# Will this change to a Trainium2 kernel pass its check?

The kernel runs 4 model parts in a row (eva02, gmlpl, whispd, pythia410) on the 8 cores of one Trainium2 chip. It is written with Tile and Bass and kept as a source tree under src/, which a build step joins into one file. The check builds it, runs it in the instruction-level simulator with the race detector on, and compares the outputs with a reference. The source before the change passes.

## The change

~~~diff
--- a/src/eva02/steps.py
+++ b/src/eva02/steps.py
@@ -7,7 +7,7 @@
 from src.eva02 import ffn, front, own
 def project(env, k, p):
     pairs, a = env.arena.pairs, env.arena
-    w, wb = p.w["a"], p.w["b"]
+    w = p.w["a"]
     with Section(env, "eva_front") as s:
         warm(env, s, k, 12)
         tabs = front.Tables(env, s, p, k)
@@ -18,31 +18,36 @@
         tabs.turn(ready)
         kr = front.Rotation(env, s, p, p.raw[:], p.kk[:], slice(0, c.TOKENS), a.pair(2, front.HALF), p.turnsin[0][:])
         qa = front.Rotation(env, s, p, w.raw[:], w.q[:], slice(0, 256), a.bank(3, 256), p.turnsin[1][:, :256])
-        qb = front.Rotation(env, s, p, wb.raw[:], wb.q[:], slice(256, 640), a.bank(1, 384), p.turnsin[0][:, :384])
         qa.swap(qraw, ready)
         kr.swap(raw, ready)
-        qbraw = front.queries(env, s, p, wb, 0, raw, None)
         kr.cosine(raw, tabs.done, on_pool=True)
         qa.cosine(qraw, tabs.done)
         qa.sine()
         kr.sine()
         qa.add()
         kr.add()
-        vdone = front.values(env, s, p, tabs.copied, ready)
-        qb.swap(qbraw)
-        qb.cosine(qbraw, tabs.done)
-        qb.sine(kr.done)
-        qb.add()
         s.keep(kr.done, p.raw, p.kk)
         s.keep(qa.done, w.raw, w.q)
-        s.keep(qb.done, wb.raw, wb.q)
-        s.keep(s.now("pe"), p.ht, p.wk, p.wq, p.wv, p.rot, k.ident)
-        s.keep(vdone, p.v, pairs[3], pairs[4])
-        s.keep([qb.read, qbraw], pairs[0])
+        s.keep(s.now("pe"), p.ht, p.wk, p.wq, p.rot, k.ident)
+        s.keep(raw, pairs[0])
         s.keep([qa.read, qraw], pairs[1])
         s.keep(kr.read, pairs[2])
-        s.keep(qb.done, *p.turnsin, p.cos, p.sin, p.cols.cols)
-        s.keep(vdone, p.cols.cols, p.bq8)
+        s.keep(tabs.copied, pairs[3])
+        s.keep(ready, pairs[3], pairs[4])
+        s.keep(s.now("dve"), *p.turnsin, p.cos, p.sin, p.cols.cols, p.rot, p.bq8)
+def late_projections(env, s, p, k, pipe):
+    a, wb = env.arena, p.w["b"]
+    vdone = front.values(env, s, p, None, None)
+    qbraw = front.queries(env, s, p, wb, 4, None, None)
+    qb = front.Rotation(env, s, p, wb.raw[:], wb.q[:], slice(256, 640), a.bank(5, 384), p.turnsin[0][:, :384])
+    qb.swap(qbraw)
+    qb.cosine(qbraw, None)
+    qb.sine()
+    qb.add()
+    pipe.mixed[-1], pipe.copied[-2], pipe.copied[-1], s.bank7 = vdone, qbraw, qb.read, vdone
+    s.keep(qb.done, wb.raw, wb.q, p.turnsin[0], p.cos, p.sin)
+    s.keep(s.now("pe"), p.ht, p.wq, p.wv, p.rot)
+    s.keep([vdone, qbraw], p.v, p.bq8)
 def columns(env, k, *sets):
     with Section(env, "columns") as s:
         free = None
~~~

## Review

The diff adds late_projections in src/eva02/steps.py, which sets pipe.mixed, pipe.copied and s.bank7; no hunk shown calls it. This look asks where these names, project and the values and queries functions are defined or used in src.

~~~text
$ grep -rnE 'late_projections|bank7|\.mixed|\.copied|def values|def queries|class Rotation|class Tables|steps\.project|project\(' src
src/gmlpl/pieces.py:23:        wait(nc.vector, t, s.bank7)
src/schedule.py:42:    eva.project(env, k, e)
src/common/warm.py:7:    wait(env.nc.tensor, s.bank7)
src/common/warm.py:23:            wait(self.env.nc.tensor, s.bank7)
src/common/warm.py:25:            s.bank7 = [s.bank7, t]
src/common/section.py:29:        self.lines, self.kept, self.bank7 = env.lines, {}, None
src/whispd/self_attention.py:9:def project(env, s, p, k, ready, free=None):
src/whispd/source.py:37:    def values(self, s, i):
src/whispd/steps.py:24:        got = self_attention.project(env, s, p, k, ready)
src/whispd/cross_attention.py:32:    def values(h):
src/pythia410/attention.py:54:def values(env, s, p, k, banks, ready, new_ready, free=None):
src/pythia410/load.py:7:def values(env, p, stream, after=None):
src/eva02/front.py:26:class Tables:
src/eva02/front.py:49:            self.done = self.copied = s.dve(nc.vector.tensor_copy((p.cos, p.sin)[i][:], ps))
src/eva02/front.py:104:class Rotation:
src/eva02/front.py:132:def queries(env, s, p, w, bank, free, ready):
src/eva02/front.py:141:def values(env, s, p, free, ready):
src/eva02/steps.py:8:def project(env, k, p):
src/eva02/steps.py:31:        vdone = front.values(env, s, p, tabs.copied, ready)
src/eva02/attention.py:17:        self.scored, self.top, self.expd, self.normed, self.turned, self.copied, self.valued = ({} for _ in range(7))
src/eva02/attention.py:18:        self.mixed, self.freed = {}, [None, None]
src/eva02/attention.py:56:        wait(nc.tensor, self.normed.get(u), self.copied.get(u - 2))
src/eva02/attention.py:70:        self.copied[u] = t
src/eva02/attention.py:72:    def values(self, u):
src/eva02/attention.py:76:        wait(nc.tensor, self.copied.get(u), self.mixed.get(u // 2 - 1))
src/eva02/attention.py:84:            t = self.mixed[i] = self.s.act(nc.scalar.activation(out=w.mixt[:, i * 128:(i + 1) * 128], in_=mix, func=Act.Identity, bias=p.cols("b_v")))
src/eva02/attention.py:111:        wait(nc.tensor, self.mixed.get(i), free)
~~~

The grep shows no late_projections in src before the change; pipe.mixed is read at src/eva02/attention.py:76 and 111, pipe.copied at 56 and 76. Following those lines: what does attention.py do with values, copied and mixed, and does it call anything the diff names?

~~~text
$ cat -n src/eva02/attention.py | sed -n '1,80p'
1	from concourse.mybir import AluOpType as Alu
2	from concourse.mybir import ActivationFunctionType as Act
3	from src.common.env import AX
4	from src.common.section import wait
5	from src.common.warm import warm
6	from src.eva02 import config as c
7	HALF = c.TOKENS // 2
8	class Pipeline:
9	    def __init__(self, env, p, k, wave, warmers=0):
10	        self.env, self.nc, self.p, self.k, self.w = env, env.nc, p, k, p.w[wave]
11	        self.warmers = warmers
12	        self.units = [(slot, h) for slot in c.WAVES[wave] for h in range(c.HEADS)]
13	        self.n = len(self.units)
14	        self.round, self.turn, self.pair_of = 0, 0, []
15	    def use(self, s):
16	        self.s = s
17	        self.scored, self.top, self.expd, self.normed, self.turned, self.copied, self.valued = ({} for _ in range(7))
18	        self.mixed, self.freed = {}, [None, None]
19	        return self
20	    def take(self):
21	        pair, self.turn = self.turn % 2, self.turn + 1
22	        return pair, self.freed[pair]
23	    def give(self, pair, tick):
24	        self.freed[pair] = tick
25	    def scores(self, u):
26	        slot, h = self.units[u]
27	        nc, p, rows = self.nc, self.p, slice(64 * h, 64 * h + 64)
28	        pair, free = self.take()
29	        self.pair_of.append(pair)
30	        ps = self.env.arena.pair(pair, HALF)
31	        wait(nc.tensor, free)
32	        for i in range(2):
33	            mm = nc.tensor.matmul(ps[:, i, :], lhsT=self.w.q[rows, u // 2 * 128:(u // 2 + 1) * 128], rhs=p.kk[rows, i * HALF:(i + 1) * HALF], start=True, stop=True)
34	        t = self.scored[u] = self.s.pe(mm)
35	        self.s.keep(t, self.w.q, p.kk, self.env.arena.pairs[pair])
36	    def maximum(self, u):
37	        nc, p, pair = self.nc, self.p, self.pair_of[u]
38	        wait(nc.vector, self.scored.get(u), self.expd.get(u - 2))
39	        t = self.top[u] = self.s.dve(nc.vector.tensor_reduce(out=p.neg[u % 2][:], in_=self.env.arena.pair(pair, HALF), axis=AX.XY, op=Alu.max, negate=True))
40	        self.s.keep(t, p.neg[u % 2], self.env.arena.pairs[pair])
41	    def exponential(self, u):
42	        nc, p, pair, i = self.nc, self.p, self.pair_of[u], u % 2
43	        wait(nc.scalar, self.top.get(u), self.turned.get(u - 2))
44	        t = self.expd[u] = self.s.act(nc.scalar.activation(out=p.p[i][:].rearrange("p (i n) -> p i n", i=2), in_=self.env.arena.pair(pair, HALF), func=Act.Exp, bias=p.neg[i][:], accum_out=p.sum[i][:]))
45	        self.give(pair, t)
46	        self.s.keep(t, p.neg[i], p.p[i], p.sum[i], self.env.arena.pairs[pair])
47	    def normalize(self, u):
48	        nc, p, i = self.nc, self.p, u % 2
49	        wait(nc.vector, self.expd.get(u))
50	        wait(nc.vector, self.s.dve(nc.vector.reciprocal(p.sum[i][:], p.sum[i][:])))
51	        t = self.normed[u] = self.s.dve(nc.vector.tensor_scalar(out=p.p[i][:], in0=p.p[i][:], scalar1=p.sum[i][:], scalar2=None, op0=Alu.mult))
52	        self.s.keep(t, p.p[i], p.sum[i])
53	    def transpose(self, u):
54	        nc, p = self.nc, self.p
55	        pt = self.env.arena.bank16(4 + u % 2, c.TOKENS)
56	        wait(nc.tensor, self.normed.get(u), self.copied.get(u - 2))
57	        for j in range(c.SLOTS):
58	            mm = nc.tensor.transpose(pt[:, j * 128:(j + 1) * 128], p.p[u % 2][:, j * 128:(j + 1) * 128], self.k.ident[:])
59	        t = self.turned[u] = self.s.pe(mm)
60	        self.s.keep(t, p.p[u % 2], self.k.ident, self.env.arena.pairs[2])
61	    def copy(self, u):
62	        nc, p, i = self.nc, self.p, u % 2
63	        pt = self.env.arena.bank16(4 + i, c.TOKENS)
64	        if u % 3 == 0 or self.env.fill.left:
65	            wait(nc.vector, self.turned.get(u), self.valued.get(u - 2))
66	            t = self.s.dve(nc.vector.tensor_copy(p.pt[i][:], pt))
67	        else:
68	            wait(nc.scalar, self.turned.get(u), self.valued.get(u - 2))
69	            t = self.s.act(nc.scalar.copy(p.pt[i][:], pt))
70	        self.copied[u] = t
71	        self.s.keep(t, p.pt[i], self.env.arena.pairs[2])
72	    def values(self, u):
73	        slot, h = self.units[u]
74	        nc, p, rows, w = self.nc, self.p, slice(64 * h, 64 * h + 64), self.w
75	        mix = self.env.arena.bank(6, 128)
76	        wait(nc.tensor, self.copied.get(u), self.mixed.get(u // 2 - 1))
77	        for j in range(c.SLOTS):
78	            mm = nc.tensor.matmul(mix[rows, :], lhsT=p.v[:, j, rows], rhs=p.pt[u % 2][:, j * 128:(j + 1) * 128], start=j == 0, stop=j == c.SLOTS - 1)
79	        t = self.valued[u] = self.s.pe(mm)
80	        self.s.keep(t, p.v, p.pt[u % 2], self.env.arena.pairs[3])
~~~

The same grep shows src/eva02/attention.py:84 setting mixed from the scalar engine and 111 waiting on it before a further step. This look asks how the remaining lines of the file drive the pipeline and whether any hook there reaches late_projections.

~~~text
$ cat -n src/eva02/attention.py | sed -n '81,150p'
81	        if h == 1:
82	            i = u // 2
83	            wait(nc.scalar, t)
84	            t = self.mixed[i] = self.s.act(nc.scalar.activation(out=w.mixt[:, i * 128:(i + 1) * 128], in_=mix, func=Act.Identity, bias=p.cols("b_v")))
85	            self.s.keep(t, w.mixt, p.cols.cols, self.env.arena.pairs[3])
86	    def run(self, rounds):
87	        for _ in range(rounds):
88	            r, self.round = self.round, self.round + 1
89	            if r == 0:
90	                self.scores(0)
91	                self.maximum(0)
92	                self.exponential(0)
93	                self.scores(1)
94	                warm(self.env, self.s, self.k, 8)
95	            if r + 1 < self.n:
96	                self.maximum(r + 1)
97	                self.exponential(r + 1)
98	            if r + 2 < self.n:
99	                self.scores(r + 2)
100	            self.env.fill.put(self.s) or warm(self.env, self.s, self.k, self.warmers)
101	            if r < self.n:
102	                self.normalize(r)
103	                self.transpose(r)
104	            if 0 <= r - 1 < self.n:
105	                self.copy(r - 1)
106	                self.values(r - 1)
107	    def out(self, i):
108	        nc, p, w, s = self.nc, self.p, self.w, self.s
109	        pair, free = self.take()
110	        ps = self.env.arena.pair(pair)
111	        wait(nc.tensor, self.mixed.get(i), free)
112	        for h in range(2):
113	            mm = nc.tensor.matmul(ps[:, h, :], lhsT=w.mixt[:, i * 128:(i + 1) * 128], rhs=p.wo[:, h * 512:(h + 1) * 512], start=True, stop=True)
114	        t = s.pe(mm)
115	        wait(nc.vector, t)
116	        a = s.dve(nc.vector.tensor_copy(w.part[:, i, 0:512], ps[:, 0, :]))
117	        wait(nc.scalar, t)
118	        b = s.act(nc.scalar.copy(w.part[:, i, 512:1024], ps[:, 1, :]))
119	        self.give(pair, [a, b])
120	        s.keep(t, w.mixt, p.wo)
121	        s.keep([a, b], w.part, self.env.arena.pairs[pair])
122	    def finish(self):
123	        self.run(self.n + 1 - self.round)
124	        for i in range(self.w.n):
125	            self.out(i)
~~~

Lines 86-106 of src/eva02/attention.py drive the pipeline with env.fill.put and no hook to late_projections shows there. Two hazards stand: wb.q never written before scoring reads it, and the projections landing in banks 4 to 7. Where is a Pipeline made, run and handed a section, and is any late step called by name?

~~~text
$ grep -rnE 'late|Pipeline|pipe\b|\.use\(|getattr|\.run\(|\.fill\b|hasattr|globals\(' src
src/main.py:9:    schedule.run(tc, ins, outs)
src/schedule.py:11:from src.eva02.attention import Pipeline
src/schedule.py:35:    pa, pb = Pipeline(env, e, k, "a", 2), Pipeline(env, e, k, "b", 2)
src/schedule.py:44:    Source(env, w, k, env.fill)
src/schedule.py:94:    eva.pieces(env, len(env.fill.left))
src/schedule.py:104:    EvaPieces(env, e, k, eb).down(env.fill)
src/schedule.py:112:        eva.pieces(env, len(env.fill.left))
src/schedule.py:141:    GmlpPieces(env, g, k, gb).output(env.fill)
src/schedule.py:147:        eva.pieces(env, len(env.fill.left))
src/schedule.py:166:        stream, env.fill = Stream(env), Fill(env)
src/whispd/steps.py:35:        env.fill.put(s, 2) or warm(env, s, k, 6)
src/whispd/steps.py:41:        env.fill.put(s, 1)
src/whispd/cross_attention.py:38:    env.fill.put(s, 2)
src/whispd/cross_attention.py:40:    env.fill.put(s, 1)
src/pythia410/project.py:57:    env.fill.put(s, 1) or warm(env, s, k, 4)
src/pythia410/steps.py:12:        env.fill.put(s, 2) or warm(env, s, k, 8)
src/pythia410/attention.py:41:    env.fill.put(s, 1) or warm(env, s, k, 5)
src/build.py:6:module's names by string (globals(), getattr on a module), assignments to another module's names.
src/build.py:52:            if ours and (n not in self.tree.body or getattr(n, "level", 0)):
src/build.py:85:        at = f"{path_of(self.name)}:{getattr(n, 'lineno', 0)}"
src/build.py:116:            outer = [*a.defaults, *filter(None, a.kw_defaults), *getattr(n, "decorator_list", ())]
src/build.py:117:            outer += [x for x in (*(y.annotation for y in args), getattr(n, "returns", None)) if x]
src/eva02/steps.py:56:            env.fill.put(s, n)
src/eva02/steps.py:57:def attend(env, pipe, rounds=None):
src/eva02/steps.py:59:        pipe.use(s)
src/eva02/steps.py:60:        pipe.run(rounds) if rounds else pipe.finish()
src/eva02/attention.py:8:class Pipeline:
src/eva02/attention.py:64:        if u % 3 == 0 or self.env.fill.left:
src/eva02/attention.py:100:            self.env.fill.put(self.s) or warm(self.env, self.s, self.k, self.warmers)
src/eva02/attention.py:123:        self.run(self.n + 1 - self.round)
~~~

The first grep put the call eva.project(env, k, e) at src/schedule.py:42, and the last grep shows both Pipelines made at src/schedule.py:35. This look asks what follows project in the schedule, and whether anything there reaches late_projections before scoring wave b.

~~~text
$ cat -n src/schedule.py | sed -n '20,75p'
20	from src.pythia410 import config as pc
21	from src.pythia410 import load as pload
22	from src.pythia410 import steps as pythia
23	from src.pythia410.plan import Plan as PythiaPlan
24	from src.whispd import config as wc
25	from src.whispd import enter as wenter
26	from src.whispd import load as wload
27	from src.whispd import steps as whisp
28	from src.whispd.plan import Plan as WhispPlan
29	from src.whispd.source import Source
30	ZONES = (("const", 1792), ("front", 43520), ("main", 22528), ("wave_a", 33920), ("wave_b", 44288), ("side", 58496), ("link", 8192))
31	ORDERED = {mybir.EngineType.PE, mybir.EngineType.Activation, mybir.EngineType.DVE, mybir.EngineType.Pool}
32	TO_DRAM = "R (b a) d -> S b (R a) d"
33	def program(env, k, stream, e, g, w, q):
34	    ea, eb, ga, gb = e.w["a"], e.w["b"], g.w["a"], g.w["b"]
35	    pa, pb = Pipeline(env, e, k, "a", 2), Pipeline(env, e, k, "b", 2)
36	    e.cols2.clear(env)
37	    w.cols.clear(env)
38	    eload.first(env, e, stream)
39	    wload.mask(env, w)
40	    eload.second(env, e, stream)
41	    wload.source(env, w, stream)
42	    eva.project(env, k, e)
43	    eva.columns(env, k, e.cols2, w.cols)
44	    Source(env, w, k, env.fill)
45	    eload.third(env, e, stream)
46	    gload.weights(env, g, stream)
47	    with meet(env, "a", ea.land[:]) as m:
48	        eva.attend(env, pa)
49	        m.scatter(ea.part[:], a=16)
50	    k.select(env)
51	    with meet(env, "a", ea.rows[:]) as m:
52	        eva.attend(env, pb, 3)
53	        eva.own_rows(env, k, e, "a", pb)
54	        m.gather(ea.xn[:], SPREAD, a=16)
55	    wload.attention_weights(env, w, stream, after=ea.x1)
56	    with meet(env, "b", eb.land[:]) as m:
57	        eva.attend(env, pb)
58	        m.scatter(eb.part[:], a=16)
59	    with meet(env, "a", ea.st_all[:]) as m:
60	        eva.gate(env, k, e, "a")
61	        m.gather(ea.st_rows[:], STATS)
62	    wload.ffn_weights(env, w, stream, after=ea.ht)
63	    with meet(env, "b", eb.rows[:]) as m:
64	        eva.own_rows(env, k, e, "b", 2)
65	        m.gather(eb.xn[:], SPREAD, a=16)
66	    with meet(env, "a", ea.land[:]) as m:
67	        eva.down(env, k, e, "a")
68	        m.scatter(ea.part[:], a=16)
69	    eva.gate(env, k, e, "b", [0])
70	    with meet(env, "a", ga.rows[:], env.y0[0:2]) as m:
71	        eva.finish(env, k, e, "a", 2)
72	        gmlp.norm_rows(env, g, "a", ea.out)
73	        m.gather(ga.xn[:], SPREAD, a=16)
74	        m.gather(ea.out[:], TO_DRAM, a=16)
75	    eva.gate(env, k, e, "b", [1])
~~~

The first grep put Rotation, queries and values at src/eva02/front.py:104, 132 and 141. The diff passes None for free and ready to values and queries there. This look asks which banks they write and what they wait on.

~~~text
$ cat -n src/eva02/front.py | sed -n '100,158p'
100	    raw = s.act(nc.scalar.activation(out=p.raw[:].rearrange("p (h n) -> p h n", h=2), in_=ps, func=Act.Identity, bias=p.cols("b_k")))
101	    wait(nc.vector, s.pe(mm))
102	    qraw = s.dve(nc.vector.tensor_scalar(out=w.raw[:], in0=pq, scalar1=p.cols("b_q"), scalar2=0.125, op0=Alu.add, op1=Alu.mult))
103	    return raw, qraw
104	class Rotation:
105	    def __init__(self, env, s, p, src, dst, cols, ps, tmp):
106	        self.env, self.s, self.p, self.src, self.dst, self.cols, self.ps, self.tmp = env, s, p, src, dst, cols, ps, tmp
107	        self.two = len(ps.shape) == 3
108	    def view(self, t):
109	        return t.rearrange("p (h n) -> p h n", h=2) if self.two else t
110	    def swap(self, raw, free=None):
111	        nc = self.env.nc
112	        wait(nc.tensor, raw, free)
113	        if self.two:
114	            for h in range(2):
115	                mm = nc.tensor.matmul(self.ps[:, h, :], lhsT=self.p.rot[:], rhs=self.src[:, h * HALF:(h + 1) * HALF], start=True, stop=True)
116	        else:
117	            mm = nc.tensor.matmul(self.ps, lhsT=self.p.rot[:], rhs=self.src, start=True, stop=True)
118	        self.swapped = self.s.pe(mm)
119	    def cosine(self, raw, tables, on_pool=False):
120	        nc = self.env.nc
121	        engine, mark = (nc.gpsimd, self.s.pool) if on_pool else (nc.vector, self.s.dve)
122	        wait(engine, raw, tables)
123	        self.first = mark(engine.tensor_tensor(out=self.dst, in0=self.src, in1=self.p.cos[:, self.cols], op=Alu.mult))
124	    def sine(self, before=None):
125	        nc = self.env.nc
126	        wait(nc.vector, self.swapped, before)
127	        self.read = self.s.dve(nc.vector.tensor_tensor(out=self.view(self.tmp), in0=self.ps, in1=self.view(self.p.sin[:, self.cols]), op=Alu.mult))
128	    def add(self):
129	        wait(self.env.nc.vector, self.first, self.read)
130	        self.done = self.s.dve(self.env.nc.vector.tensor_tensor(out=self.dst, in0=self.dst, in1=self.tmp, op=Alu.add))
131	        return self.done
132	def queries(env, s, p, w, bank, free, ready):
133	    nc = env.nc
134	    t0, n = w.slots[0] * 128, w.n * 128
135	    ps = env.arena.bank(bank, n)
136	    wait(nc.tensor, free, ready)
137	    for kt in range(c.KT):
138	        mm = nc.tensor.matmul(ps, lhsT=p.wq[:, kt, :], rhs=p.ht[:, kt, t0:t0 + n], start=kt == 0, stop=kt == c.KT - 1)
139	    wait(nc.scalar, s.pe(mm))
140	    return s.act(nc.scalar.activation(out=w.raw[:], in_=ps, func=Act.Identity, scale=0.125, bias=p.bq8[:]))
141	def values(env, s, p, free, ready):
142	    nc, a = env.nc, env.arena
143	    wait(nc.tensor, free, ready)
144	    for i in range(c.SLOTS):
145	        ps = a.bank(6 + i // 4, 512)[:, (i % 4) * 128:(i % 4 + 1) * 128]
146	        for kt in range(c.KT):
147	            mm = nc.tensor.matmul(ps, lhsT=p.ht[:, kt, i * 128:(i + 1) * 128], rhs=p.wv[:, kt, :], start=kt == 0, stop=kt == c.KT - 1)
148	        if i == 3:
149	            t = s.pe(mm)
150	    wait(nc.scalar, t)
151	    a1 = s.act(nc.scalar.copy(p.v[:, 0:4, :].rearrange("p i e -> p (i e)"), a.bank(6)))
152	    wait(nc.scalar, s.pe(mm))
153	    return s.act(nc.scalar.copy(p.v[:, 4, :], a.bank(7, 128)))
~~~

src/schedule.py:42-48 goes from project to attend(pa) without naming late_projections, and src/eva02/front.py:132-153 fills wb.raw and p.v. This look asks, from the attend hit at src/eva02/steps.py:57, whether attend calls the new function, and how the rest of project reads before the change.

~~~text
$ cat -n src/eva02/steps.py | sed -n '1,75p'
1	from concourse.mybir import ActivationFunctionType as Act
2	from src.common import shared_stats
3	from src.common.rows import turn_slots
4	from src.common.section import Section, wait
5	from src.common.warm import prime, warm
6	from src.eva02 import config as c
7	from src.eva02 import ffn, front, own
8	def project(env, k, p):
9	    pairs, a = env.arena.pairs, env.arena
10	    w, wb = p.w["a"], p.w["b"]
11	    with Section(env, "eva_front") as s:
12	        warm(env, s, k, 12)
13	        tabs = front.Tables(env, s, p, k)
14	        normed = front.norm(env, s, p, {4: tabs.columns})
15	        tabs.expand()
16	        ready = front.turn(env, s, p, k, normed, tabs)
17	        raw, qraw = front.keys_queries(env, s, p, w, ready)
18	        tabs.turn(ready)
19	        kr = front.Rotation(env, s, p, p.raw[:], p.kk[:], slice(0, c.TOKENS), a.pair(2, front.HALF), p.turnsin[0][:])
20	        qa = front.Rotation(env, s, p, w.raw[:], w.q[:], slice(0, 256), a.bank(3, 256), p.turnsin[1][:, :256])
21	        qb = front.Rotation(env, s, p, wb.raw[:], wb.q[:], slice(256, 640), a.bank(1, 384), p.turnsin[0][:, :384])
22	        qa.swap(qraw, ready)
23	        kr.swap(raw, ready)
24	        qbraw = front.queries(env, s, p, wb, 0, raw, None)
25	        kr.cosine(raw, tabs.done, on_pool=True)
26	        qa.cosine(qraw, tabs.done)
27	        qa.sine()
28	        kr.sine()
29	        qa.add()
30	        kr.add()
31	        vdone = front.values(env, s, p, tabs.copied, ready)
32	        qb.swap(qbraw)
33	        qb.cosine(qbraw, tabs.done)
34	        qb.sine(kr.done)
35	        qb.add()
36	        s.keep(kr.done, p.raw, p.kk)
37	        s.keep(qa.done, w.raw, w.q)
38	        s.keep(qb.done, wb.raw, wb.q)
39	        s.keep(s.now("pe"), p.ht, p.wk, p.wq, p.wv, p.rot, k.ident)
40	        s.keep(vdone, p.v, pairs[3], pairs[4])
41	        s.keep([qb.read, qbraw], pairs[0])
42	        s.keep([qa.read, qraw], pairs[1])
43	        s.keep(kr.read, pairs[2])
44	        s.keep(qb.done, *p.turnsin, p.cos, p.sin, p.cols.cols)
45	        s.keep(vdone, p.cols.cols, p.bq8)
46	def columns(env, k, *sets):
47	    with Section(env, "columns") as s:
48	        free = None
49	        for cols in sets:
50	            wait(env.nc.tensor, free)
51	            free = cols.turn(env, k.ident, s)
52	            s.keep(free, cols.cols, env.arena.pairs[3])
53	def pieces(env, n):
54	    if n:
55	        with Section(env, "pieces") as s:
56	            env.fill.put(s, n)
57	def attend(env, pipe, rounds=None):
58	    with Section(env, "eva_attend") as s:
59	        pipe.use(s)
60	        pipe.run(rounds) if rounds else pipe.finish()
61	def own_rows(env, k, p, wave, pair, idle=0):
62	    with Section(env, f"eva_own_{wave}") as s:
63	        warm(env, s, k, idle)
64	        own.after_attention(env, s, p, k, p.w[wave], pair if isinstance(pair, int) else pair.take()[0])
65	def gate(env, k, p, wave, slots=None, idle=0):
66	    w, pairs = p.w[wave], env.arena.pairs
67	    slots = range(w.n) if slots is None else slots
68	    with Section(env, f"eva_gate_{wave}") as s:
69	        warm(env, s, k, idle)
70	        ready = None
71	        if 0 in slots:
72	            ready = turn_slots(env, s, k, w.rows, w.ht, (4, 5, 6), p.cols2, "g_m", "b_m", (1, 3, 5))
73	            s.keep(ready[-3:], pairs[2], pairs[3])
74	            s.keep(ready, p.cols2.cols)
75	        prime(env, s, k, Act.Silu)
~~~

The keep calls of the diff and bank7 belong to the class at src/common/section.py:29. This look asks what keep records and what leaving a Section does to tiles.

~~~text
$ cat -n src/common/section.py | sed -n '1,80p'
1	from collections import namedtuple
2	Tick = namedtuple("Tick", "line n")
3	class Line:
4	    def __init__(self, tc, name, step=1):
5	        self.sem, self.step, self.n = tc.alloc_semaphore(name), step, 0
6	    def mark(self, inst):
7	        inst.then_inc(self.sem, self.step)
8	        self.n += self.step
9	        return Tick(self, self.n)
10	    @property
11	    def now(self):
12	        return Tick(self, self.n)
13	def flat(ticks):
14	    for t in ticks:
15	        if isinstance(t, (list, tuple)) and not isinstance(t, Tick):
16	            yield from flat(t)
17	        elif t is not None:
18	            yield t
19	def wait(engine, *ticks):
20	    top = {}
21	    for t in flat(ticks):
22	        if t.n > top.get(t.line, 0):
23	            top[t.line] = t.n
24	    for line, n in top.items():
25	        engine.wait_ge(line.sem, n)
26	class Section:
27	    def __init__(self, env, name):
28	        self.env, self.name, self.done = env, name, {}
29	        self.lines, self.kept, self.bank7 = env.lines, {}, None
30	    def __enter__(self):
31	        for line in self.lines.values():
32	            line.n = 0
33	        self.guard = self.env.tc.tile_critical(name=self.name, done=self.done)
34	        self.guard.__enter__()
35	        return self
36	    def __exit__(self, *error):
37	        if error[0] is None:
38	            for (_, line), (tensor, n) in self.kept.items():
39	                self.done.setdefault((line.sem, n), []).append(tensor[:])
40	            for line in self.lines.values():
41	                if line.n:
42	                    self.done.setdefault((line.sem, line.n), [])
43	        return self.guard.__exit__(*error)
44	    def pe(self, inst):
45	        return self.lines["pe"].mark(inst)
46	    def act(self, inst):
47	        return self.lines["act"].mark(inst)
48	    def dve(self, inst):
49	        return self.lines["dve"].mark(inst)
50	    def pool(self, inst):
51	        return self.lines["pool"].mark(inst)
52	    def now(self, name):
53	        return self.lines[name].now
54	    def keep(self, ticks, *tensors):
55	        for tick in flat([ticks]):
56	            for tensor in tensors:
57	                key = tensor.name, tick.line
58	                if tick.n > self.kept.get(key, (None, 0))[1]:
59	                    self.kept[key] = tensor, tick.n
~~~

With no caller printed for the new function, p.v and wb.q may reach their readers unwritten. This look asks where p.v, w.q and p.wv are placed in memory and what writes them in the eva02 sources.

~~~text
$ grep -rnE '\.v\b|\.q\b|\.raw\b|\.wv\b|def tile|"(v|q|raw|wv|ht|kk|bq8|turnsin)"|\bq=|\bv=' src/eva02
src/eva02/front.py:100:    raw = s.act(nc.scalar.activation(out=p.raw[:].rearrange("p (h n) -> p h n", h=2), in_=ps, func=Act.Identity, bias=p.cols("b_k")))
src/eva02/front.py:102:    qraw = s.dve(nc.vector.tensor_scalar(out=w.raw[:], in0=pq, scalar1=p.cols("b_q"), scalar2=0.125, op0=Alu.add, op1=Alu.mult))
src/eva02/front.py:140:    return s.act(nc.scalar.activation(out=w.raw[:], in_=ps, func=Act.Identity, scale=0.125, bias=p.bq8[:]))
src/eva02/front.py:147:            mm = nc.tensor.matmul(ps, lhsT=p.ht[:, kt, i * 128:(i + 1) * 128], rhs=p.wv[:, kt, :], start=kt == 0, stop=kt == c.KT - 1)
src/eva02/front.py:151:    a1 = s.act(nc.scalar.copy(p.v[:, 0:4, :].rearrange("p i e -> p (i e)"), a.bank(6)))
src/eva02/front.py:153:    return s.act(nc.scalar.copy(p.v[:, 4, :], a.bank(7, 128)))
src/eva02/plan.py:12:        self.wk, self.wq, self.wv = (t(f"e_w{n}", [128, c.KT, c.COLS]) for n in "kqv")
src/eva02/plan.py:17:        self.raw = t("e_rawk", [128, c.TOKENS])
src/eva02/plan.py:37:        self.v = t("e_v", [128, c.SLOTS, c.COLS])
src/eva02/plan.py:53:        self.raw = t(f"e_raw_{w}", [128, n * 128])
src/eva02/plan.py:54:        self.q = t(f"e_q_{w}", [128, n * 128])
src/eva02/steps.py:19:        kr = front.Rotation(env, s, p, p.raw[:], p.kk[:], slice(0, c.TOKENS), a.pair(2, front.HALF), p.turnsin[0][:])
src/eva02/steps.py:20:        qa = front.Rotation(env, s, p, w.raw[:], w.q[:], slice(0, 256), a.bank(3, 256), p.turnsin[1][:, :256])
src/eva02/steps.py:21:        qb = front.Rotation(env, s, p, wb.raw[:], wb.q[:], slice(256, 640), a.bank(1, 384), p.turnsin[0][:, :384])
src/eva02/steps.py:36:        s.keep(kr.done, p.raw, p.kk)
src/eva02/steps.py:37:        s.keep(qa.done, w.raw, w.q)
src/eva02/steps.py:38:        s.keep(qb.done, wb.raw, wb.q)
src/eva02/steps.py:39:        s.keep(s.now("pe"), p.ht, p.wk, p.wq, p.wv, p.rot, k.ident)
src/eva02/steps.py:40:        s.keep(vdone, p.v, pairs[3], pairs[4])
src/eva02/attention.py:33:            mm = nc.tensor.matmul(ps[:, i, :], lhsT=self.w.q[rows, u // 2 * 128:(u // 2 + 1) * 128], rhs=p.kk[rows, i * HALF:(i + 1) * HALF], start=True, stop=True)
src/eva02/attention.py:35:        self.s.keep(t, self.w.q, p.kk, self.env.arena.pairs[pair])
src/eva02/attention.py:78:            mm = nc.tensor.matmul(mix[rows, :], lhsT=p.v[:, j, rows], rhs=p.pt[u % 2][:, j * 128:(j + 1) * 128], start=j == 0, stop=j == c.SLOTS - 1)
src/eva02/attention.py:80:        self.s.keep(t, p.v, p.pt[u % 2], self.env.arena.pairs[3])
src/eva02/load.py:7:    w = {n: [(t, t[:], s("eva02_w_" + n).rearrange("(p k) n -> p k n", p=128))] for t, n in ((p.wk, "k"), (p.wq, "q"), (p.wv, "v"))}
src/eva02/load.py:9:    stream.load(*[[(p.x[i], p.x[i][:], x[tile * 128:(tile + 1) * 128, :])] for i, tile in enumerate(c.ORDER)], w["v"])
src/eva02/load.py:11:    stream.load(gains, w["k"], w["q"], p.cols.loads(), tables, queue="act")
~~~

The hits show p.v and wb.q placed at src/eva02/plan.py:37 and 54, with front.values at src/eva02/front.py:151-153 as the writer of p.v. attend at src/eva02/steps.py:57-60 makes no call to late_projections. How do the libraries treat a read of a tile that was never written, at build or in simulation?

~~~text
$ grep -rnE '[Uu]ninit|[Uu]nwritten|never written|not written|before (it|being|any) (is |was )?writ|read.before.write|without.*writ(e|ten)|no writer' lib/concourse
(library or docs, not printed)
~~~

src/eva02/plan.py:12, 37 and 54 build e_wv, e_v and the per-wave q through a helper t. This look asks in which zone and order they are placed.

~~~text
$ cat -n src/eva02/plan.py | sed -n '1,75p'
1	from src.common.arena import F32
2	from src.common.columns import Columns
3	from src.common.norm import NormBuffers, STATS
4	from src.eva02 import config as c
5	class Plan:
6	    def __init__(self, env, k):
7	        a, s = env.arena, env.src
8	        t = a["front"].take
9	        self.x = [t(f"e_x{i}", [128, c.D]) for i in range(c.SLOTS)]
10	        self.xn = [t(f"e_xn{i}", [128, c.D]) for i in range(c.SLOTS)]
11	        self.ht = t("e_ht", [128, c.KT, c.TOKENS])
12	        self.wk, self.wq, self.wv = (t(f"e_w{n}", [128, c.KT, c.COLS]) for n in "kqv")
13	        self.cs = t("e_cs", [128, 2, c.SLOTS, 32])
14	        self.csx = t("e_csx", [128, 2, c.SLOTS, 128])
15	        self.ga16 = t("e_ga16", [128, 2, c.KT])
16	        self.ga = t("e_ga", [128, 2, c.KT], F32)
17	        self.raw = t("e_rawk", [128, c.TOKENS])
18	        self.ln1 = [NormBuffers(a["front"], f"e_ln1_{i}", 128, c.D, k.power) for i in range(c.SLOTS)]
19	        self.turnsin = [t("e_turnsin0", [128, c.TOKENS])]
20	        a["front"].rewind()
21	        self.wgu = t("e_wgu", [128, c.KT, 2, c.FF])
22	        self.wdown = t("e_wdown", [c.FFW, c.FFK, c.D])
23	        t = a["main"].take
24	        self.brow = [None, t("e_brow1", [1, c.D])]
25	        self.bgu = t("e_bgu", [1, 2, c.FF])
26	        self.silu = [t(f"e_silu{i}", [128, c.FF]) for i in range(2)]
27	        vec = [(n, s("eva02_" + n), 128) for n in ("g_m", "b_m")] + [(n, s("eva02_" + n), c.FFW) for n in ("g_hid", "b_hid")]
28	        self.cols2 = Columns(env, a["main"], "e2", 6, vec)
29	        env.main_free = a["main"].at
30	        self.brow[0] = t("e_brow0", [1, c.D])
31	        self.cos = t("e_cos", [128, c.TOKENS])
32	        self.sin = t("e_sin", [128, c.TOKENS])
33	        self.rot = t("e_rot", [128, 128])
34	        self.turnsin.append(t("e_turnsin1", [128, 384]))
35	        self.bq8 = t("e_bq8", [128, 1], F32)
36	        self.kk = t("e_kk", [128, c.TOKENS])
37	        self.v = t("e_v", [128, c.SLOTS, c.COLS])
38	        self.neg = [t(f"e_neg{i}", [128, 1], F32) for i in range(2)]
39	        self.sum = [t(f"e_sum{i}", [128, 1], F32) for i in range(2)]
40	        self.p = [t(f"e_p{i}", [128, c.TOKENS]) for i in range(2)]
41	        self.pt = [t(f"e_pt{i}", [128, c.TOKENS]) for i in range(2)]
42	        self.wo = t("e_wo", [128, c.D])
43	        self.w = {w: Wave(env, a["wave_" + w], k, w) for w in c.WAVES}
44	        self.cols = Columns(env, a["main"], "e", 6, [(n, s("eva02_" + n), 128) for n in ("b_q", "b_k", "b_v")])
45	class Wave:
46	    def __init__(self, env, zone, k, w):
47	        t, n, own = zone.take, len(c.WAVES[w]), c.own_rows(w)
48	        self.name, self.slots, self.own, self.n = w, c.WAVES[w], own, n
49	        self.land = t(f"e_land_{w}", [128, n, c.D])
50	        self.rows = t(f"e_rows_{w}", [128, n, c.D])
51	        self.ht = t(f"e_ht2_{w}", [128, c.KT, n * 128])
52	        self.part = t(f"e_part_{w}", [128, n, c.D])
53	        self.raw = t(f"e_raw_{w}", [128, n * 128])
54	        self.q = t(f"e_q_{w}", [128, n * 128])
55	        self.mixt = t(f"e_mixt_{w}", [128, n * 128])
56	        self.xo = t(f"e_xo_{w}", [own, c.D])
57	        self.x1 = t(f"e_x1_{w}", [own, c.D], F32)
58	        self.xn = t(f"e_xn2_{w}", [own, c.D])
59	        self.ln = NormBuffers(zone, f"e_ln2_{w}", own, c.D, k.power)
60	        self.hid = t(f"e_hid_{w}", [128, n, c.FF])
61	        self.hst = t(f"e_hst_{w}", [128, n, STATS], F32)
62	        self.st_rows = t(f"e_str_{w}", [n * STATS, 128], F32)
63	        self.st_all = t(f"e_sta_{w}", [n * STATS, 8, 128], F32)
64	        self.mv = t(f"e_mv_{w}", [128, n, 2], F32)
65	        self.hidt = t(f"e_hidt_{w}", [c.FFW, c.FFK, n * 128])
66	        self.out = env.arena["link"].take(f"e_out_{w}", [own, c.D])
~~~

The ShadowMemory stub at lib/concourse/bass_interp_rust.pyi:453 and 462 lists a check, on by default, that raises when a read finds bytes that are unwritten or were last written through a different tensor. Open from the src/build.py:6 hit: does joining the source refuse an uncalled function such as late_projections?

~~~text
$ cat -n src/build.py | sed -n '1,75p'
1	"""Joins the modules under src/ into the graded kernel file: python src/build.py [output file].
2	
3	The modules import each other as usual, by full path: "from src.common.arena import place", "from src.common import arena".
4	The walk starts at src/main.py. In the joined file each module's top-level names get the module's path as a prefix, so two
5	modules may use the same name. Not supported: "import *", imports of src modules inside a function, look-ups of a
6	module's names by string (globals(), getattr on a module), assignments to another module's names.
7	"""
8	import ast
9	import json
10	import sys
11	from pathlib import Path
12	
13	SRC = Path(__file__).resolve().parent
14	NAME = (SRC / "NAME").read_text().strip()
15	FUNCS = (ast.FunctionDef, ast.AsyncFunctionDef, ast.Lambda)
16	COMPS = (ast.ListComp, ast.SetComp, ast.DictComp, ast.GeneratorExp)
17	
18	
19	def path_of(module):
20	    return SRC.parent / (module.replace(".", "/") + ".py")
21	
22	
23	def bound(nodes):
24	    """Names that these statements bind in their own scope."""
25	    out, todo = set(), list(nodes)
26	    while todo:
27	        n = todo.pop()
28	        if isinstance(n, (ast.FunctionDef, ast.AsyncFunctionDef, ast.ClassDef)):
29	            out.add(n.name)
30	        elif isinstance(n, (ast.Import, ast.ImportFrom)):
31	            out |= {(a.asname or a.name).split(".")[0] for a in n.names}
32	        elif isinstance(n, COMPS):
33	            todo += [x for x in ast.walk(n) if isinstance(x, ast.NamedExpr)]
34	        elif not isinstance(n, ast.Lambda):
35	            if isinstance(n, ast.Name) and not isinstance(n.ctx, ast.Load):
36	                out.add(n.id)
37	            if isinstance(n, (ast.ExceptHandler, ast.MatchAs, ast.MatchStar)) and n.name:
38	                out.add(n.name)
39	            todo += ast.iter_child_nodes(n)
40	    return out
41	
42	
43	class Module:
44	    def __init__(self, name):
45	        self.name, self.text = name, path_of(name).read_text()
46	        self.tree = ast.parse(self.text, str(path_of(name)))
47	        self.prefix = "" if name == "src.main" else name.removeprefix("src.").replace(".", "_") + "__"
48	        self.names, self.modules, self.drop, self.edits, self.strong, self.futures = {}, {}, [], [], set(), []
49	        for n in ast.walk(self.tree):
50	            ours = isinstance(n, ast.ImportFrom) and (n.level or (n.module or "").split(".")[0] == "src")
51	            ours = ours or isinstance(n, ast.Import) and any(a.name.split(".")[0] == "src" for a in n.names)
52	            if ours and (n not in self.tree.body or getattr(n, "level", 0)):
53	                sys.exit(f"{path_of(name)}:{n.lineno}: import src modules at the top of the file, by full path")
54	            if ours:
55	                self.drop.append(n)
56	                for a in n.names:
57	                    if isinstance(n, ast.Import):
58	                        if not a.asname:
59	                            sys.exit(f"{path_of(name)}:{n.lineno}: write 'import {a.name} as x'")
60	                        self.modules[a.asname] = a.name
61	                    elif path_of(f"{n.module}.{a.name}").exists():
62	                        self.modules[a.asname or a.name] = f"{n.module}.{a.name}"
63	                    else:
64	                        self.names[a.asname or a.name] = (n.module, a.name, n.lineno)
65	            elif isinstance(n, ast.ImportFrom) and n.module == "__future__":
66	                self.drop.append(n)
67	        self.own = bound(n for n in self.tree.body if n not in self.drop)
68	        self.imports = list(dict.fromkeys([m for m, _, _ in self.names.values()] + list(self.modules.values())))
69	
70	    def resolve(self, name, at):
71	        if name in self.own:
72	            return self.name, self.prefix + name
73	        if name not in self.names:
74	            sys.exit(f"{at}: {self.name} has no name {name}")
75	        module, there, line = self.names[name]
~~~

Lines 1-75 of src/build.py refuse certain imports and unresolved names; they show no refusal of an uncalled function, though the rest of that file was not read. How does the check end when attend(pa) reaches the read of p.v at src/eva02/attention.py:78, after project no longer calls front.values?

## Verdict

1. The change takes front.values, front.queries and the qb Rotation out of project and puts them in late_projections. Neither the diff nor src, grepped for "late", contains a call to it: src/schedule.py:42-48 runs project, then attend(pa), and attend (src/eva02/steps.py:57-60) calls use and then run or finish.
2. Before, front.values wrote p.v (src/eva02/front.py:151, 153) and qb wrote wb.q inside project; keep at src/eva02/steps.py:38 and 40 published both. Now nothing called in the lines read writes either.
3. Heaviest risk: attend(pa) enters Pipeline.run; in round 1 values(0) multiplies p.v (src/eva02/attention.py:78) after waiting on copied[0] (line 76; mixed.get(-1) is None). Since nothing called writes p.v, the matmul reads e_v (src/eva02/plan.py:37) unwritten. The simulator's check for unwritten reads is on by default, so it likely stops there. wb.q would be next, at line 33 with pb.
4. What late_projections does with PSUM banks 4 to 7, its entries in mixed and copied, and its bank7 tick are not exercised, because the function does not run; no wait on them can block.
5. qa and kr keep their ticks, sources and banks; kr.add follows the pool cosine, so the DVE tick covers cos and turnsin[0].
6. Open: Tile refusing an unwritten tile at build, and the rest of src/build.py. No line read shows such a refusal; weighed as unlikely.

Forecast: bad read.

## The check

~~~text
tile_stack_eva02_gmlpl_whispd_pythia410.py: 50 modules, 2453 lines
E   concourse.bass_interp.WorkerFailure: Worker process crashed during simulation: 1 (exit code 1), 2 (exit code 1), 3 (exit code 1), 4 (exit code 1), 5 (exit code 1), 6 (exit code 1), 7 (exit code 1), 8 (exit code 1)
E   Worker 1 raised RuntimeError: Attempt to read data for sbuf tensor timed_kernel/e_v_161 (id: 63) accessed memory that's uninitialized [len(self.mem_ids) = 256]
E   caused by RuntimeError: in instruction I-830: OpDebugInfo(OpDebugInfoData { op_name: None, tensorizer_id: None, filename: Some("tile_stack_eva02_gmlpl_whispd_pythia410.py"), lineno: Some(396), bass_funcname: Some("eva02_attention__Pipeline.values"), kernel_name: Some("test_tile_stack_eva02_gmlpl_whispd_pythia410:timed_kernel"), 
E   (The other workers' errors are in this exception's `raised`, and on stderr.)
1 failed
~~~

## Finding the cause

All 8 workers crash; worker 1 stops at Pipeline.values on e_v uninitialized, as src/eva02/attention.py:78 suggested. late_projections reads p.ht, p.wq and p.wv in the front zone, which src/eva02/plan.py:20-22 rewinds. What does eload.third, at src/schedule.py:45, load there?

~~~text
$ cat -n src/eva02/load.py | sed -n '1,40p'
1	from concourse import bass
2	from src.eva02 import config as c
3	def by_k(ap):
4	    return ap.rearrange("(k p) n -> p k n", p=128)
5	def first(env, p, stream):
6	    s, x = env.src, env.src("eva02_x")
7	    w = {n: [(t, t[:], s("eva02_w_" + n).rearrange("(p k) n -> p k n", p=128))] for t, n in ((p.wk, "k"), (p.wq, "q"), (p.wv, "v"))}
8	    tables = [(p.cs, p.cs[:, i], s("eva02_" + n).rearrange("(s p) e -> p s e", p=128)) for i, n in enumerate(("cos", "sin"))]
9	    stream.load(*[[(p.x[i], p.x[i][:], x[tile * 128:(tile + 1) * 128, :])] for i, tile in enumerate(c.ORDER)], w["v"])
10	    gains = [(p.ga16, p.ga16[:, i], s("eva02_" + n).rearrange("(p k) -> p k", p=128)) for i, n in enumerate(("g_a", "b_a"))]
11	    stream.load(gains, w["k"], w["q"], p.cols.loads(), tables, queue="act")
12	def second(env, p, stream):
13	    s, me = env.src, env.rank_on(env.nc.sync)
14	    stream.load([(p.wo, p.wo[:], s("eva02_w_o"))], p.cols2.loads())
15	    rows = []
16	    for w in p.w.values():
17	        for i, slot in enumerate(w.slots):
18	            rows.append((w.xo, w.xo[16 * i:16 * i + 16, :], s("eva02_x")[bass.ds(me * 16 + c.ORDER[slot] * 128, 16), :]))
19	    rows += [(p.brow[i], p.brow[i][:], s("eva02_b_" + n).unsqueeze(0)) for i, n in enumerate(("o", "down"))]
20	    stream.load(rows)
21	def third(env, p, stream, after=None):
22	    s = env.src
23	    gu = [(p.wgu, p.wgu[:, :, i, :], by_k(s("eva02_w_" + n))) for i, n in enumerate(("gate", "up"))]
24	    stream.load(gu, [(p.bgu, p.bgu[:, i, :], s("eva02_b_" + n).unsqueeze(0)) for i, n in enumerate(("gate", "up"))])
25	    stream.load([(p.wdown, p.wdown[:], s("eva02_w_down").rearrange("(j p) n -> p j n", p=c.FFW))])
~~~

src/schedule.py:44 builds a Source with env.fill, and the Source class at src/whispd/source.py has a values method that may share banks with the late projections. This look asks which banks its pieces use and on what they wait.

~~~text
$ cat -n src/whispd/source.py | sed -n '1,60p'
1	from concourse.mybir import ActivationFunctionType as Act
2	from src.common.section import wait
3	from src.common.warm import BANK
4	from src.whispd import config as c
5	class Source:
6	    def __init__(self, env, p, k, fill):
7	        self.env, self.nc, self.p, self.k = env, env.nc, p, k
8	        for kt in range(c.KT):
9	            fill.add(lambda s, kt=kt: self.turn(s, kt))
10	        for g in range(len(c.GROUPS)):
11	            for h in range(2):
12	                fill.add(lambda s, g=g, h=h: self.keys(s, g, h))
13	        for i in range(c.ST):
14	            fill.add(lambda s, i=i: self.values(s, i))
15	    def turn(self, s, kt):
16	        nc, p = self.nc, self.p
17	        ps = self.env.arena.bank16(BANK, c.SRC)
18	        for i in range(c.ST):
19	            tr = nc.tensor.transpose(ps[:, i * 128:(i + 1) * 128], p.mem[:, i, kt * 128:(kt + 1) * 128], self.k.ident[:])
20	        t = s.pe(tr)
21	        wait(nc.scalar, t)
22	        u = s.act(nc.scalar.copy(p.memt[:, kt, :], ps))
23	        s.keep(t, p.mem, self.k.ident)
24	        s.keep(u, p.memt)
25	        return u
26	    def keys(self, s, g, h):
27	        nc, p, (x, m) = self.nc, self.p, c.GROUPS[g]
28	        ps, cols = self.env.arena.bank(BANK, 384, m), slice(h * 384, (h + 1) * 384)
29	        for kt in range(c.KT):
30	            mm = nc.tensor.matmul(ps, lhsT=p.wckv[:, kt, 0, x:x + m], rhs=p.memt[:, kt, cols], start=kt == 0, stop=kt == c.KT - 1)
31	        t = s.pe(mm)
32	        wait(nc.scalar, t)
33	        u = s.act(nc.scalar.activation(out=p.ckt[g][:, cols], in_=ps, func=Act.Identity, bias=p.cols(f"b_ck{g}")))
34	        s.keep(t, p.wckv, p.memt)
35	        s.keep(u, p.ckt[g], p.cols.cols)
36	        return u
37	    def values(self, s, i):
38	        nc, p = self.nc, self.p
39	        ps = self.env.arena.bank(BANK, c.COLS)
40	        nc.tensor.matmul(ps, lhsT=self.k.ones[:], rhs=p.bv[:, 1, :], start=True, stop=False)
41	        for kt in range(c.KT):
42	            mm = nc.tensor.matmul(ps, lhsT=p.memt[:, kt, i * 128:(i + 1) * 128], rhs=p.wckv[:, kt, 1, :], start=False, stop=kt == c.KT - 1)
43	        t = s.pe(mm)
44	        wait(nc.scalar, t)
45	        u = s.act(nc.scalar.copy(p.cv[:, i, :], ps))
46	        s.keep(t, p.memt, p.wckv, self.k.ones, p.bv)
47	        s.keep(u, p.cv)
48	        return u
~~~

late_projections sets s.bank7 to vdone, and the first grep shows s.bank7 read at src/common/warm.py:7, 23 and 25. This look asks which accesses of bank 7 in warm and Fill wait on it.

~~~text
$ cat -n src/common/warm.py | sed -n '1,40p'
1	from src.common.section import wait
2	BANK = 7
3	def warm(env, s, k, n):
4	    if not n:
5	        return None
6	    from_ident = k.ident[:].unsqueeze(1).to_broadcast([128, 4, 128])
7	    wait(env.nc.tensor, s.bank7)
8	    for _ in range(n):
9	        mm = env.nc.tensor.matmul(env.arena.bank(BANK), lhsT=k.ident[:], rhs=from_ident, start=True, stop=True)
10	    t = s.pe(mm)
11	    s.keep(t, k.ident, *env.arena.homes([BANK]))
12	    return t
13	def prime(env, s, k, func):
14	    s.keep(s.act(env.nc.scalar.activation(out=k.prime[:], in_=k.ones[:, :1], func=func)), k.prime, k.ones)
15	class Fill:
16	    def __init__(self, env):
17	        self.env, self.left = env, []
18	    def add(self, work):
19	        self.left.append(work)
20	    def put(self, s, n=1):
21	        found = bool(self.left)
22	        for _ in range(min(n, len(self.left))):
23	            wait(self.env.nc.tensor, s.bank7)
24	            t = self.left.pop(0)(s)
25	            s.bank7 = [s.bank7, t]
26	            s.keep(t, *self.env.arena.homes([BANK]))
27	        return found
~~~

The tree now holds the changed kernel, and late_projections was meant to have a caller. This look asks where its name, the stream loads and the zone positions (rewind, main_free) stand in src, to choose the place of the call.

~~~text
$ grep -rnE 'late_projections|def third|eload\.|rewind\(|main_free|turnsin|def load\(|def bank|def pair|pairs =' src
src/gmlpl/plan.py:27:            a["wave_" + w].rewind()
src/gmlpl/steps.py:9:    pairs = env.arena.pairs
src/gmlpl/steps.py:19:    w, pairs = p.w[wave], env.arena.pairs
src/gmlpl/steps.py:42:    w, pairs = p.w[wave], env.arena.pairs
src/schedule.py:38:    eload.first(env, e, stream)
src/schedule.py:40:    eload.second(env, e, stream)
src/schedule.py:45:    eload.third(env, e, stream)
src/common/arena.py:20:    def rewind(self, to=None):
src/common/arena.py:32:        self.pairs = [nc.alloc_psum_tensor(f"banks{i}", [128, 1 + (i < 3), 512], F32) for i in range(5)]
src/common/arena.py:37:    def bank(self, i, n=512, rows=128):
src/common/arena.py:39:    def bank16(self, i, n=1024, rows=128):
src/common/arena.py:41:    def pair(self, i, n=512, rows=128):
src/common/stream.py:8:    def load(self, *groups, queue="sp", after=None):
src/whispd/plan.py:24:        a["side"].rewind(at)
src/whispd/plan.py:31:        a["side"].rewind(at)
src/whispd/plan.py:44:        zone.rewind(env.main_free)
src/whispd/plan.py:48:        zone.rewind(at)
src/whispd/plan.py:50:        zone.rewind(at)
src/whispd/plan.py:57:        zone.rewind(at)
src/whispd/plan.py:76:        zone.rewind(start)
src/whispd/plan.py:78:        zone.rewind(start)
src/whispd/plan.py:80:        zone.rewind(start)
src/whispd/plan.py:83:        zone.rewind(start)
src/pythia410/plan.py:9:        zone.rewind()
src/pythia410/plan.py:13:        zone.rewind(env.block_diagonal)
src/pythia410/plan.py:15:        a["front"].rewind()
src/pythia410/plan.py:20:        zone.rewind()
src/pythia410/plan.py:32:        zone.rewind(env.whisp_outputs)
src/pythia410/plan.py:37:        zone.rewind(env.main_free)
src/pythia410/plan.py:42:        zone.rewind(env.whisp_y[1])
src/build.py:158:def load(name):
src/eva02/front.py:57:        pairs = p.rot[:].rearrange("p (e two) -> p e two", two=2)
src/eva02/plan.py:19:        self.turnsin = [t("e_turnsin0", [128, c.TOKENS])]
src/eva02/plan.py:20:        a["front"].rewind()
src/eva02/plan.py:29:        env.main_free = a["main"].at
src/eva02/plan.py:34:        self.turnsin.append(t("e_turnsin1", [128, 384]))
src/eva02/steps.py:19:        kr = front.Rotation(env, s, p, p.raw[:], p.kk[:], slice(0, c.TOKENS), a.pair(2, front.HALF), p.turnsin[0][:])
src/eva02/steps.py:20:        qa = front.Rotation(env, s, p, w.raw[:], w.q[:], slice(0, 256), a.bank(3, 256), p.turnsin[1][:, :256])
src/eva02/steps.py:37:        s.keep(s.now("dve"), *p.turnsin, p.cos, p.sin, p.cols.cols, p.rot, p.bq8)
src/eva02/steps.py:38:def late_projections(env, s, p, k, pipe):
(45 lines in all)
~~~

eload.third, issued at src/schedule.py:45 before attend(pa), loads e_wgu and e_wdown into the rewound front zone, from which ht, wq and wv were taken too, so late reads would come after that load. This look asks how Stream.load orders its transfers and which queues it takes, to judge moving the load.

~~~text
$ cat -n src/common/stream.py | sed -n '1,50p'
1	RING = 12
2	class Stream:
3	    def __init__(self, env, ring=RING):
4	        self.env = env
5	        self.sems = [env.tc.alloc_semaphore(f"load_{i}") for i in range(ring)]
6	        self.next = 0
7	        self.queues = {"sp": env.nc.sync, "act": env.nc.scalar}
8	    def load(self, *groups, queue="sp", after=None):
9	        issue = self.queues[queue]
10	        done = {}
11	        with self.env.tc.tile_critical(name="load", done=done):
12	            if after is not None:
13	                issue.keepalive_nop([issue.lower_ap(after[:])])
14	            for group in groups:
15	                sem = self.sems[self.next % len(self.sems)]
16	                self.next += 1
17	                count = 0
18	                for _, out, src in group:
19	                    issue.dma_start(out=out, in_=src).then_inc(sem, 16)
20	                    count += 16
21	                done[(sem, count)] = list({id(t): t[:] for t, _, _ in group}.values())
22	                if after is not None:
23	                    done[(sem, count)].append(after[:])
24	                    after = None
~~~

Moving the load of src/schedule.py:45 past attend(pa) puts it next to the meet block at lines 47-49, whose meaning no printed line gives. This look asks where meet, scatter and gather are defined and which file holds them.

~~~text
$ grep -rnE 'def meet|class Meet|def scatter|def gather|import meet|def weights|stream\.load' src
src/gmlpl/load.py:3:def weights(env, p, stream, after=None):
src/gmlpl/load.py:7:    stream.load([(p.wpos, p.wpos[:], s("gmlpl_w_pos0").rearrange("(i p) n -> p i n", p=128))], win, after=after)
src/gmlpl/load.py:15:    stream.load(rows, p.cols.loads(), [(p.wout, p.wout[:], s("gmlpl_w_out0").rearrange("(j p) n -> p j n", p=128))])
src/common/exchange.py:6:class Meeting:
src/common/exchange.py:13:    def gather(self, src, pattern, **sizes):
src/common/exchange.py:15:    def scatter(self, src, pattern=SCATTER, **sizes):
src/common/exchange.py:18:def meet(env, stream, *dsts):
src/whispd/load.py:7:    stream.load(
src/whispd/load.py:13:    stream.load(
src/whispd/load.py:18:    stream.load([(p.wup, p.wup[:], by_k(env, "up"))], [(p.wdown, p.wdown[:], by_k(env, "down"))], after=after)
src/whispd/load.py:21:    stream.load([(tile, tile[:], by_k(env, name))], after=after)
src/pythia410/attention.py:26:def weights(env, s, p, k, banks, ready, free=None):
src/pythia410/load.py:6:    stream.load(*[piece(env, "k", p.kc[i], i * c.CHUNK, c.CHUNK) for i in chunks], after=after)
src/pythia410/load.py:8:    stream.load(*[piece(env, "v", p.vc, i, c.B // 2) for i in (0, c.B // 2)], after=after)
src/pythia410/load.py:15:    stream.load(small, [(p.wqkv, p.wqkv[:, :, i, :], by_k(env, n)) for i, n in enumerate(("q", "k", "v"))], [(p.wo, p.wo[:], s("pythia410_w_o"))], after=after)
src/pythia410/load.py:18:    stream.load([(p.wup, p.wup[:], by_k(env, "up"))], [(p.wdown, p.wdown[:], by_k(env, "down"))], after=after)
src/pythia410/load.py:20:    stream.load([(p.brow[i], p.brow[i][:], env.src("pythia410_b_" + n).unsqueeze(0)) for i, n in enumerate(("o", "down"))])
src/eva02/load.py:9:    stream.load(*[[(p.x[i], p.x[i][:], x[tile * 128:(tile + 1) * 128, :])] for i, tile in enumerate(c.ORDER)], w["v"])
src/eva02/load.py:11:    stream.load(gains, w["k"], w["q"], p.cols.loads(), tables, queue="act")
src/eva02/load.py:14:    stream.load([(p.wo, p.wo[:], s("eva02_w_o"))], p.cols2.loads())
src/eva02/load.py:20:    stream.load(rows)
src/eva02/load.py:24:    stream.load(gu, [(p.bgu, p.bgu[:, i, :], s("eva02_b_" + n).unsqueeze(0)) for i, n in enumerate(("gate", "up"))])
src/eva02/load.py:25:    stream.load([(p.wdown, p.wdown[:], s("eva02_w_down").rearrange("(j p) n -> p j n", p=c.FFW))])
~~~

The bank numbers of late_projections (4, 5, 6, 7) go through env.arena, whose pairs stand at src/common/arena.py:32. This look asks which of pairs 2, 3 and 4 hold those banks.

~~~text
$ cat -n src/common/arena.py | sed -n '1,60p'
1	from concourse import mybir
2	BF16, F32, U8 = mybir.dt.bfloat16, mybir.dt.float32, mybir.dt.uint8
3	WIDTH = {BF16: 2, F32: 4, U8: 1}
4	BASE = 16512
5	TOP = 229312
6	HOME = (0, 0, 1, 1, 2, 2, 3, 4)
7	class Zone:
8	    def __init__(self, nc, name, start, end):
9	        self.nc, self.name, self.start, self.end, self.at, self.high = nc, name, start, end, start, start
10	    def take(self, name, shape, dtype=BF16):
11	        size = WIDTH[dtype]
12	        for n in shape[1:]:
13	            size *= n
14	        size = (size + 31) // 32 * 32
15	        assert self.at + size <= self.end, f"zone {self.name}: {name} needs {size} bytes, {self.end - self.at} left"
16	        tensor = self.nc.alloc_sbuf_tensor_at(name, list(shape), dtype, offset=self.at)
17	        self.at += size
18	        self.high = max(self.high, self.at)
19	        return tensor
20	    def rewind(self, to=None):
21	        self.at = self.start if to is None else to
22	class Arena:
23	    def __init__(self, nc, zones):
24	        self.nc = nc
25	        assert nc.sbuf_base <= BASE
26	        self.slab = nc.alloc_sbuf_tensor("arena", [128, TOP - nc.sbuf_base], U8)
27	        at, self.zones = BASE, {}
28	        for name, size in zones:
29	            self.zones[name] = Zone(nc, name, at, at + size)
30	            at += size
31	        assert at <= TOP, f"zones reach {at - TOP} bytes past the end"
32	        self.pairs = [nc.alloc_psum_tensor(f"banks{i}", [128, 1 + (i < 3), 512], F32) for i in range(5)]
33	    def __getitem__(self, name):
34	        return self.zones[name]
35	    def homes(self, banks):
36	        return [self.pairs[i] for i in sorted({HOME[b] for b in banks})]
37	    def bank(self, i, n=512, rows=128):
38	        return self.pairs[HOME[i]][:rows, i % 2 if i < 6 else 0, :n]
39	    def bank16(self, i, n=1024, rows=128):
40	        return self.pairs[HOME[i]][:].bitcast(BF16)[:rows, i % 2 if i < 6 else 0, :n]
41	    def pair(self, i, n=512, rows=128):
42	        return self.pairs[i][:rows, :, :n]
~~~

src/common/arena.py:6 puts banks 4 and 5 in pairs 2, bank 6 in pairs 3 and bank 7 in pairs 4; src/common/exchange.py:18 holds meet. What do meet, scatter and gather do?

~~~text
$ cat -n src/common/exchange.py | sed -n '1,45p'
1	from contextlib import contextmanager
2	from src.common.env import GROUPS
3	SCATTER = "R (S a) b n -> S (R a) b n"
4	SPREAD = "R (b a) n -> S (R a) b n"
5	STATS = "R p f -> S p R f"
6	class Meeting:
7	    def __init__(self, cc, dsts):
8	        self.cc, self.left = cc, list(zip(dsts, cc.sems))
9	    def send(self, src, **word):
10	        dst, sem = self.left.pop(0)
11	        inc = self.cc.remote_dma_broadcast_einops(dst, src, remote_sem=sem, **word)
12	        self.cc.wait_inc(sem, inc, acquire=[dst])
13	    def gather(self, src, pattern, **sizes):
14	        self.send(src, repeat=pattern, sizes=sizes or None)
15	    def scatter(self, src, pattern=SCATTER, **sizes):
16	        self.send(src, rearrange=pattern, sizes=sizes)
17	@contextmanager
18	def meet(env, stream, *dsts):
19	    with env.tc.collective(replica_groups=GROUPS, shared_outs=list(dsts), sems=len(dsts), stream=stream) as cc:
20	        yield Meeting(cc, dsts)
~~~

The changed project keeps pairs 3 with tabs.copied and pairs 0 with raw, while late_projections, once called, writes banks 4 to 7. This look asks which banks Tables and turn use and which engines last touch them in project.

~~~text
$ cat -n src/eva02/front.py | sed -n '24,100p'
24	            beside[i]()
25	    return out
26	class Tables:
27	    def __init__(self, env, s, p, k):
28	        self.env, self.s, self.p, self.k = env, s, p, k
29	        self.rows_turned = p.cols.turn_pe(env, k.ident, s)
30	    def expand(self):
31	        nc, p, s = self.env.nc, self.p, self.s
32	        self.expanded = []
33	        for i in range(2):
34	            for two in range(2):
35	                dst = p.csx[:, i].rearrange("p s (h e two) -> p s h e two", h=c.HEADS, two=2)[:, :, :, :, two]
36	                src = p.cs[:, i].unsqueeze(2).to_broadcast([128, c.SLOTS, c.HEADS, 32])
37	                t = s.pool(nc.gpsimd.tensor_copy(dst, src))
38	            self.expanded.append(t)
39	        s.keep(t, p.cs)
40	    def turn(self, ready):
41	        nc, p, s = self.env.nc, self.p, self.s
42	        for i in range(2):
43	            ps = self.env.arena.bank16(6 + i, c.TOKENS)
44	            wait(nc.tensor, self.expanded[i], ready[6 + i])
45	            for j, tile in enumerate(c.ORDER):
46	                tr = nc.tensor.transpose(ps[:, j * 128:(j + 1) * 128], p.csx[:, i, tile, :], self.k.ident[:])
47	            u = s.pe(tr)
48	            wait(nc.vector, u)
49	            self.done = self.copied = s.dve(nc.vector.tensor_copy((p.cos, p.sin)[i][:], ps))
50	        s.keep(u, p.csx)
51	    def columns(self):
52	        nc, p, s = self.env.nc, self.p, self.s
53	        s.keep(s.dve(nc.vector.tensor_copy(p.ga[:], p.ga16[:])), p.ga16)
54	        ct = p.cols.turn_dve(self.env, s, self.rows_turned)
55	        wait(nc.vector, ct)
56	        self.bq8 = s.dve(nc.vector.tensor_scalar(out=p.bq8[:], in0=p.cols("b_q"), scalar1=0.125, scalar2=None, op0=Alu.mult))
57	        pairs = p.rot[:].rearrange("p (e two) -> p e two", two=2)
58	        ident = self.k.ident[:].rearrange("p (e two) -> p e two", two=2)
59	        nc.vector.tensor_scalar_mul(pairs[:, :, 0], ident[:, :, 1], -1.0)
60	        self.free = s.dve(nc.vector.tensor_copy(pairs[:, :, 1], ident[:, :, 0]))
61	def turn(env, s, p, k, normed, tables):
62	    nc, a = env.nc, env.arena
63	    turned = [None] * c.KT
64	    def block(kt, i):
65	        tr = nc.tensor.transpose(a.bank16(kt, c.TOKENS)[:, i * 128:(i + 1) * 128], p.xn[i][:, kt::c.KT], k.ident[:])
66	        if i == c.SLOTS - 1:
67	            turned[kt] = s.pe(tr)
68	    for i in range(c.SLOTS):
69	        wait(nc.tensor, normed[i])
70	        for kt in range(6):
71	            block(kt, i)
72	    wait(nc.tensor, tables.free)
73	    for kt in (6, 7):
74	        for i in range(c.SLOTS):
75	            block(kt, i)
76	    ready = []
77	    for kt in range(c.KT):
78	        ps, g, b = a.bank16(kt, c.TOKENS), p.ga[:, 0, kt:kt + 1], p.ga[:, 1, kt:kt + 1]
79	        if kt in ON_ACT:
80	            wait(nc.scalar, turned[kt], tables.free)
81	            ready.append(s.act(nc.scalar.activation(out=p.ht[:, kt, :], in_=ps, func=Act.Identity, scale=g, bias=b)))
82	        else:
83	            wait(nc.vector, turned[kt])
84	            ready.append(s.dve(nc.vector.tensor_scalar(out=p.ht[:, kt, :], in0=ps, scalar1=g, scalar2=b, op0=Alu.mult, op1=Alu.add)))
85	    s.keep(turned[-1], *p.x, *p.xn)
86	    s.keep(ready, p.ga)
87	    return ready
88	def keys_queries(env, s, p, w, ready):
89	    nc, a = env.nc, env.arena
90	    ps, pq = a.pair(0, HALF), a.bank(2, w.n * 128)
91	    t0 = w.slots[0] * 128
92	    for kt in range(c.KT):
93	        wait(nc.tensor, ready[:3], ready[kt])
94	        for h in range(2):
95	            mm = nc.tensor.matmul(ps[:, h, :], lhsT=p.wk[:, kt, :], rhs=p.ht[:, kt, h * HALF:(h + 1) * HALF], start=kt == 0, stop=kt == c.KT - 1)
96	        if kt == c.KT - 1:
97	            t = s.pe(mm)
98	        mm = nc.tensor.matmul(pq, lhsT=p.wq[:, kt, :], rhs=p.ht[:, kt, t0:t0 + w.n * 128], start=kt == 0, stop=kt == c.KT - 1)
99	    wait(nc.scalar, t)
100	    raw = s.act(nc.scalar.activation(out=p.raw[:].rearrange("p (h n) -> p h n", h=2), in_=ps, func=Act.Identity, bias=p.cols("b_k")))
~~~

meet at src/common/exchange.py:18-20 opens a collective that yields a Meeting; Tables.turn ends on a DVE copy, and attend's first matmul reads p.kk, kept with a later DVE tick. Does the check pass when attend(pa) runs late_projections and eload.third follows that block?

The message names e_v, read uninitialized in Pipeline.values, src/eva02/attention.py:78. The change moved front.values, the writer of p.v at src/eva02/front.py:151 and 153, from project into late_projections, defined at src/eva02/steps.py:38, and left that function without a caller; wb.q lost its writer in the same way. A call in attend(pa) alone would likely not do: eload.third, src/schedule.py:45, comes before it in program order and loads e_wgu and e_wdown into the rewound front zone, from which e_ht, e_wq and e_wv were taken earlier, behind e_x and e_xn (src/eva02/plan.py:9-22). The patch calls late_projections after scores(1), once use has reset the tick tables, and puts eload.third after attend(pa).

~~~diff
--- a/src/eva02/attention.py
+++ b/src/eva02/attention.py
@@ -83,7 +83,7 @@
             wait(nc.scalar, t)
             t = self.mixed[i] = self.s.act(nc.scalar.activation(out=w.mixt[:, i * 128:(i + 1) * 128], in_=mix, func=Act.Identity, bias=p.cols("b_v")))
             self.s.keep(t, w.mixt, p.cols.cols, self.env.arena.pairs[3])
-    def run(self, rounds):
+    def run(self, rounds, late=None):
         for _ in range(rounds):
             r, self.round = self.round, self.round + 1
             if r == 0:
@@ -91,6 +91,8 @@
                 self.maximum(0)
                 self.exponential(0)
                 self.scores(1)
+                if late:
+                    late(self.env, self.s, self.p, self.k, self)
                 warm(self.env, self.s, self.k, 8)
             if r + 1 < self.n:
                 self.maximum(r + 1)
@@ -119,8 +121,8 @@
         self.give(pair, [a, b])
         s.keep(t, w.mixt, p.wo)
         s.keep([a, b], w.part, self.env.arena.pairs[pair])
-    def finish(self):
-        self.run(self.n + 1 - self.round)
+    def finish(self, late=None):
+        self.run(self.n + 1 - self.round, late)
         for i in range(self.w.n):
             self.out(i)
 
--- a/src/eva02/steps.py
+++ b/src/eva02/steps.py
@@ -59,10 +59,10 @@
     if n:
         with Section(env, "pieces") as s:
             env.fill.put(s, n)
-def attend(env, pipe, rounds=None):
+def attend(env, pipe, rounds=None, late=None):
     with Section(env, "eva_attend") as s:
         pipe.use(s)
-        pipe.run(rounds) if rounds else pipe.finish()
+        pipe.run(rounds, late) if rounds else pipe.finish(late)
 def own_rows(env, k, p, wave, pair, idle=0):
     with Section(env, f"eva_own_{wave}") as s:
         warm(env, s, k, idle)
--- a/src/schedule.py
+++ b/src/schedule.py
@@ -42,11 +42,11 @@
     eva.project(env, k, e)
     eva.columns(env, k, e.cols2, w.cols)
     Source(env, w, k, env.fill)
-    eload.third(env, e, stream)
     gload.weights(env, g, stream)
     with meet(env, "a", ea.land[:]) as m:
-        eva.attend(env, pa)
+        eva.attend(env, pa, late=eva.late_projections)
         m.scatter(ea.part[:], a=16)
+    eload.third(env, e, stream)
     k.select(env)
     with meet(env, "a", ea.rows[:]) as m:
         eva.attend(env, pb, 3)
~~~

The check likely passes: p.v and wb.q are written inside attend(pa), banks 4 to 7 are guarded by the copied, mixed and bank7 ticks, and eload.third now follows attend(pa) in program order. The open risk is a hazard around the moved load.

~~~text
tile_stack_eva02_gmlpl_whispd_pythia410.py: 50 modules, 2455 lines
E   concourse.bass_interp.WorkerFailure: Worker process crashed during simulation: 1 (exit code 1), 2 (exit code 1), 3 (exit code 1), 4 (exit code 1), 5 (exit code 1), 6 (exit code 1), 7 (exit code 1), 8 (exit code 1)
E   Worker 1 raised RuntimeError: Attempt to read data for sbuf tensor timed_kernel/e_ht_126 (id: 28) accessed memory that's potentially conflicting with
E     - timed_kernel/g_win_211 (debug: Some(OpDebugInfo(OpDebugInfoData { op_name: None, tensorizer_id: None, filename: Some("tile_stack_eva02_gmlpl_whispd_pythia410.py"), lineno: Some(102), bass_funcname: Some("common_arena__Zone.take"), kernel_name: Some("test_tile_stack_eva02_gmlpl_whispd_pythia410:timed_kernel"), 
E    [len(self.mem_ids) = 256]
E   caused by RuntimeError: in instruction I-754: OpDebugInfo(OpDebugInfoData { op_name: None, tensorizer_id: None, filename: Some("tile_stack_eva02_gmlpl_whispd_pythia410.py"), lineno: Some(1208), bass_funcname: Some("eva02_front__values"), kernel_name: Some("test_tile_stack_eva02_gmlpl_whispd_pythia410:timed_kernel"), 
E   (The other workers' errors are in this exception's `raised`, and on stderr.)
1 failed
~~~

The check did not pass: values reads e_ht after g_win has been loaded over it, so gload.weights, still ahead of attend(pa), also overwrites the front zone. This look asks in which zone src/gmlpl/plan.py places g_win and the other weights.

~~~text
$ cat -n src/gmlpl/plan.py | sed -n '1,60p'
1	from concourse import bass
2	from src.common.arena import F32
3	from src.common.columns import Columns
4	from src.common.norm import NormBuffers, STATS
5	from src.gmlpl import config as c
6	class Plan:
7	    def __init__(self, env, k):
8	        a, s = env.arena, env.src
9	        t = a["front"].take
10	        env.gmlp_weights = a["front"].at
11	        self.win = t("g_win", [128, c.KT, 2, c.CH])
12	        self.wout = t("g_wout", [128, c.CK, c.D])
13	        self.wpos = t("g_wpos", [128, c.TILES, c.TOKENS])
14	        self.wt = t("g_wt", [128, c.TILES, c.TOKENS])
15	        self.gs = t("g_gs", [128, c.CH])
16	        self.bs = t("g_bs", [128, c.CH])
17	        self.v = [t(f"g_v{i}", [128, c.CH]) for i in range(c.TILES)]
18	        t = a["link"].take
19	        self.bv = t("g_bv", [1, c.CH])
20	        self.bpos = t("g_bpos", [1, c.TOKENS])
21	        self.bout = t("g_bout", [1, c.D])
22	        me = env.rank_on(env.nc.sync)
23	        vec = [(n, s("gmlpl_" + n + "0"), 128) for n in ("g_a", "b_a")]
24	        vec += [("b_u", env.ins["gmlpl_b_in0"][bass.ds(me * c.CH, c.CH)], 128)]
25	        self.cols = Columns(env, a["link"], "g", 6, vec)
26	        for w in c.WAVES:
27	            a["wave_" + w].rewind()
28	        self.w = {w: Wave(env, a["wave_" + w], k, w) for w in c.WAVES}
29	        self.part3 = a["wave_a"].take("g_part3", [96, c.D])
30	class Wave:
31	    def __init__(self, env, zone, k, w):
32	        t, n = zone.take, len(c.WAVES[w])
33	        self.name, self.tiles, self.n = w, c.WAVES[w], n
34	        self.tokens = slice(self.tiles[0] * 128, self.tiles[-1] * 128 + 128)
35	        self.part = t(f"g_part_{w}", [128, n, c.D])
36	        self.xn = t(f"g_xn_{w}", [c.OWN, c.D])
37	        self.out = t(f"g_out_{w}", [c.OWN, c.D])
38	        self.ln = NormBuffers(zone, f"g_ln_{w}", c.OWN, c.D, k.power)
39	        self.rows = t(f"g_rows_{w}", [128, n, c.D])
40	        self.ht = t(f"g_ht_{w}", [128, c.KT, n * 128])
41	        self.land = t(f"g_land_{w}", [128, n, c.D])
42	        self.u = t(f"g_u_{w}", [128, c.CK, n * 128])
43	        self.vst = t(f"g_vst_{w}", [128, n, STATS], F32)
44	        self.st_rows = t(f"g_str_{w}", [n * STATS, 128], F32)
45	        self.st_all = t(f"g_sta_{w}", [n * STATS, 8, 128], F32)
46	        self.mv = t(f"g_mv_{w}", [128, n, 2], F32)
~~~

g_win is named by the error and src/gmlpl/load.py:7 is the line of the grep for stream.load that loads win. This look asks which tensors gload.weights loads.

~~~text
$ cat -n src/gmlpl/load.py | sed -n '1,20p'
1	from concourse import bass
2	from src.gmlpl import config as c
3	def weights(env, p, stream, after=None):
4	    s, me = env.src, env.rank_on(env.nc.sync)
5	    by_k = lambda ap: ap.rearrange("(k p) n -> p k n", p=128)
6	    win = [(p.win, p.win[:, :, i, :], by_k(s("gmlpl_w_in0")[:, bass.ds(me * c.CH + i * c.INNER, c.CH)])) for i in (1, 0)]
7	    stream.load([(p.wpos, p.wpos[:], s("gmlpl_w_pos0").rearrange("(i p) n -> p i n", p=128))], win, after=after)
8	    rows = [
9	        (p.bv, p.bv[:], env.ins["gmlpl_b_in0"][bass.ds(me * c.CH + c.INNER, c.CH)].unsqueeze(0)),
10	        (p.bpos, p.bpos[:], s("gmlpl_b_pos0").rearrange("a b -> b a")),
11	        (p.bout, p.bout[:], s("gmlpl_b_out0").unsqueeze(0)),
12	        (p.gs, p.gs[:], s("gmlpl_g_s0").partition_broadcast(128)),
13	        (p.bs, p.bs[:], s("gmlpl_b_s0").partition_broadcast(128)),
14	    ]
15	    stream.load(rows, p.cols.loads(), [(p.wout, p.wout[:], s("gmlpl_w_out0").rearrange("(j p) n -> p j n", p=128))])
~~~

src/gmlpl/plan.py:9-17 places g_win, g_wout, g_wpos and the arrays after them in the same front zone behind the eva02 weights, and src/gmlpl/load.py:6-15 loads win, wpos, gs, bs and wout. Does the check pass with gload.weights placed behind eload.third, after attend(pa)?

The message names e_ht, read by values in late_projections, as conflicting with g_win. src/gmlpl/plan.py:9-11 takes g_win from the front zone, after src/eva02/plan.py:20-22 has rewound it and placed e_wgu and e_wdown, and e_ht was taken there before the rewind. The first patch moved eload.third past attend(pa) but left gload.weights ahead of it in src/schedule.py, so the load of win in src/gmlpl/load.py:6-7 was ordered before the late read of e_ht. The change set this off by moving values and queries out of project, which let e_ht, e_wq and e_wv live into attend(pa) while both loads still stood where they had died. The patch puts gload.weights directly after eload.third, in the old mutual order.

~~~diff
--- a/src/schedule.py
+++ b/src/schedule.py
@@ -42,11 +42,11 @@
     eva.project(env, k, e)
     eva.columns(env, k, e.cols2, w.cols)
     Source(env, w, k, env.fill)
-    gload.weights(env, g, stream)
     with meet(env, "a", ea.land[:]) as m:
         eva.attend(env, pa, late=eva.late_projections)
         m.scatter(ea.part[:], a=16)
     eload.third(env, e, stream)
+    gload.weights(env, g, stream)
     k.select(env)
     with meet(env, "a", ea.rows[:]) as m:
         eva.attend(env, pb, 3)
~~~

The check likely passes: the loads of src/schedule.py:45-46 now follow attend(pa) in program order, and gload.weights likely waits for its reads of e_ht, e_wq and e_wv. A new conflict would point to another load in the front zone or to the ring of load semaphores.

~~~text
tile_stack_eva02_gmlpl_whispd_pythia410.py: 50 modules, 2455 lines
Relative error of output 0 in the simulator: 5.331e-03
Relative error of output 1 in the simulator: 6.437e-03
Relative error of output 2 in the simulator: 7.844e-03
Relative error of output 3 in the simulator: 8.276e-03
1 passed
~~~

The fix was run again with one part left out at a time (lines of the changed kernel):
- src/eva02/attention.py:86: needed; without it: E   TypeError: eva02_attention__Pipeline.run() takes 2 positional arguments but 3 were given
- src/eva02/attention.py:94: needed; without it: E   concourse.bass_interp.WorkerFailure: Worker process crashed during simulation: 1 (exit code 1), 2 (exit code 1), 3 (exit code 1), 4 (exit code 1), 5 (exit code 1), 6 (exit code 1), 7 (exit code 1)
- src/eva02/attention.py:122: needed; without it: E   TypeError: eva02_attention__Pipeline.finish() takes 1 positional argument but 2 were given
- src/eva02/steps.py:62: needed; without it: E   TypeError: eva02_steps__attend() got an unexpected keyword argument 'late'
- src/eva02/steps.py:65: needed; without it: E   concourse.bass_interp.WorkerFailure: Worker process crashed during simulation: 1 (exit code 1), 2 (exit code 1), 3 (exit code 1), 4 (exit code 1), 5 (exit code 1), 6 (exit code 1), 7 (exit code 1)
- src/schedule.py:45: needed; without it: E   concourse.bass_interp.WorkerFailure: Worker process crashed during simulation: 1 (exit code 1), 2 (exit code 1), 3 (exit code 1), 4 (exit code 1), 5 (exit code 1), 6 (exit code 1), 7 (exit code 1)
- src/schedule.py:47: not needed, the check passes without it.

What is left of the fix, which passes:

~~~diff
--- a/src/eva02/attention.py
+++ b/src/eva02/attention.py
@@ -83,7 +83,7 @@
             wait(nc.scalar, t)
             t = self.mixed[i] = self.s.act(nc.scalar.activation(out=w.mixt[:, i * 128:(i + 1) * 128], in_=mix, func=Act.Identity, bias=p.cols("b_v")))
             self.s.keep(t, w.mixt, p.cols.cols, self.env.arena.pairs[3])
-    def run(self, rounds):
+    def run(self, rounds, late=None):
         for _ in range(rounds):
             r, self.round = self.round, self.round + 1
             if r == 0:
@@ -91,6 +91,8 @@
                 self.maximum(0)
                 self.exponential(0)
                 self.scores(1)
+                if late:
+                    late(self.env, self.s, self.p, self.k, self)
                 warm(self.env, self.s, self.k, 8)
             if r + 1 < self.n:
                 self.maximum(r + 1)
@@ -119,8 +121,8 @@
         self.give(pair, [a, b])
         s.keep(t, w.mixt, p.wo)
         s.keep([a, b], w.part, self.env.arena.pairs[pair])
-    def finish(self):
-        self.run(self.n + 1 - self.round)
+    def finish(self, late=None):
+        self.run(self.n + 1 - self.round, late)
         for i in range(self.w.n):
             self.out(i)
 
--- a/src/eva02/steps.py
+++ b/src/eva02/steps.py
@@ -59,10 +59,10 @@
     if n:
         with Section(env, "pieces") as s:
             env.fill.put(s, n)
-def attend(env, pipe, rounds=None):
+def attend(env, pipe, rounds=None, late=None):
     with Section(env, "eva_attend") as s:
         pipe.use(s)
-        pipe.run(rounds) if rounds else pipe.finish()
+        pipe.run(rounds, late) if rounds else pipe.finish(late)
 def own_rows(env, k, p, wave, pair, idle=0):
     with Section(env, f"eva_own_{wave}") as s:
         warm(env, s, k, idle)
--- a/src/schedule.py
+++ b/src/schedule.py
@@ -42,6 +42,9 @@
     eva.project(env, k, e)
     eva.columns(env, k, e.cols2, w.cols)
     Source(env, w, k, env.fill)
+    with meet(env, "a", ea.land[:]) as m:
+        eva.attend(env, pa, late=eva.late_projections)
+        m.scatter(ea.part[:], a=16)
     eload.third(env, e, stream)
     gload.weights(env, g, stream)
     with meet(env, "a", ea.land[:]) as m:
~~~

## Why

The change moved front.values, which writes p.v (e_v), into late_projections in src/eva02/steps.py, which nothing called; the first run bears this out: Pipeline.values read e_v uninitialized. wb.q lost its writer too, but no run isolates that.

The first try slipped where it took eload.third for the load in the way and left gload.weights ahead of attend(pa): the conflict reported for the read of e_ht in front.values was with g_win, which gload.weights loads. With gload.weights moved too, the check passed; no run shows whether eload.third had to move.

In the source before the change and in both versions that passed, front.values preceded Pipeline.values and gload.weights followed front.values in program order; in the first failing run front.values was not called, and in the second gload.weights came before it.

Read before the verdict: src/eva02/attention.py:1-80, src/eva02/attention.py:81-150, src/schedule.py:20-75, src/eva02/front.py:100-158, src/eva02/steps.py:1-75, src/common/section.py:1-80, src/eva02/plan.py:1-75, src/build.py:1-75.
